# Will this change to a Trainium2 kernel pass its check?

The kernel runs 3 model parts in a row (ditxl, bertb, codegen350) on the 8 cores of one Trainium2 chip. It is written with Tile and Bass and kept as a source tree under src/, which a build step joins into one file. The check builds it, runs it in the instruction-level simulator with the race detector on, and compares the outputs with a reference. The source before the change passes.

## The change

~~~diff
--- a/src/bertb/layer.py
+++ b/src/bertb/layer.py
@@ -1,3 +1,4 @@
+from src.common.blocks import warm
 from src.common.order import steps
 from src.bertb import attn, loads, mlp, proj, qkv
 from src.codegen350 import loads as codegen, prep
@@ -14,10 +15,12 @@
     ditxl.y_send(c)
     qkv.residual(c)
     proj.pool(c)
-    prep.turn(c)
+    prep.turn(c, c.pool, 0, c.s.ct_pool)
+    prep.twice(c)
     mlp.pool(c)
     c.pool.wait_ge(c.s.tx, SENDS * c.pool.remote_dma_broadcast_local_sem_inc)
     qkv.pe(c)
+    warm(c, 8, c.a["bw_qkv"][:, 0, 0, 0:512])
     steps(c, PE, {"S": attn.scores_pe, "T": attn.turn_pe, "X": attn.mix_pe})
     proj.pe(c)
     mlp.up_pe(c)
@@ -25,6 +28,7 @@
     prep.keys_pe(c, range(0, 6))
     mlp.columns_pe(c)
     prep.keys_pe(c, range(6, 12))
+    warm(c, 20, c.a["ck"][:, 0:2, :, :].rearrange("p i h f -> p (i h f)"), bank=6)
     for m in range(6):
         attn.exp_act(c, m)
     mlp.up_act(c)
@@ -33,6 +37,7 @@
     steps(c, DVE, {"S": attn.max_dve, "T": attn.turn_dve, "X": attn.mix_dve})
     proj.dve(c)
     mlp.up_dve(c)
+    prep.turn(c, c.dve, 1, c.s.ct_dve)
     mlp.dve(c)
     prep.keys_out(c, prep.ON_DVE)
 
--- a/src/bertb/loads.py
+++ b/src/bertb/loads.py
@@ -10,10 +10,11 @@
 def early(c):
     w = {n: c.x[f"bertb_w_{n}"][:, :].rearrange("(k p) c -> p k c", p=128) for n in ("q", "k", "v", "o", "up")}
     c.sp.wait_ge(c.s.q_pe, 10)
+    c.sp.wait_ge(c.s.rx_mix, 2 * PER_SEND)
+    for i, n in enumerate("qkv"):
+        issue(c, AT[n], c.a["bw_qkv"][:, i, :, :], w[n])
     c.sp.wait_ge(c.s.m_pe, 3)
     c.sp.wait_ge(c.s.rx_h2c, PER_SEND)
-    for i, n in enumerate("qkv"):
-        issue(c, AT[n], c.a["bw_qkv"][:, i, :, :], w[n])
     issue(c, AT["o"], c.a["bw_o"][:], w["o"])
     issue(c, AT["up"], c.a["bw_up"][:], w["up"])
 def vectors(c):
--- a/src/bertb/mlp.py
+++ b/src/bertb/mlp.py
@@ -60,5 +60,6 @@
     norms.rstd(c, a["brstd"][:], a["bmv"][:, 1:2], EPS).then_inc(s.b_pool, 1)
     g.wait_ge(s.bd_dve, 5)
     exchange.gather(c, a["bxT3_all"][:], a["bxT3"][:], s.rx_x3)
+    g.wait_ge(s.rx_x3, exchange.PER_SEND)
     exchange.gather(c, a["by_all"][:], a["by"][:], s.rx_y1)
 
--- a/src/bertb/qkv.py
+++ b/src/bertb/qkv.py
@@ -57,7 +57,7 @@
     g.wait_ge(s.b_pool, 1)
     exchange.send(c, v_all(c)[:, :], a["bv"][:].rearrange("p h e -> p (h e)"), s.rx_v, repeat="R p f -> S (R p) f")
     g.wait_ge(s.rx_k, exchange.PER_SEND)
-    g.wait_ge(s.rx_v, exchange.PER_SEND)
+    g.wait_ge(s.bv_in, 16)
 def residual(c):
     a, g, s = c.a, c.pool, c.s
     g.wait_ge(*landed(c, AT["bbo"]))
--- a/src/codegen350/attn.py
+++ b/src/codegen350/attn.py
@@ -4,7 +4,6 @@
 from src.codegen350.config import B, GROUPS, HALF
 from src.codegen350.loads import AT
 from src.codegen350.prep import FILLS, ON_DVE
-from src.codegen350.qkv import heads
 ALU, AF, X = mybir.AluOpType, mybir.ActivationFunctionType, mybir.AxisListType
 def turned(c):
     return c.a.bank(4)[0:GROUPS, 0:256].rearrange("p (s j b) -> p s j b", s=2, j=2)
@@ -21,7 +20,7 @@
     last.then_inc(c.s.cs_pe, 1)
     pe.wait_ge(c.s.cj_dve, 3)
     for j in (0, 1):
-        last = pe.matmul(new(c)[:, j : j + 1], a["cprod"][:, j].rearrange("p h i -> p (h i)"), a["ones_f"][0:64, :], start=True, stop=True)
+        last = pe.matmul(new(c)[:, j : j + 1], a["cprod"][:, j].rearrange("p h i -> p (h i)"), a["ones_f"][:], start=True, stop=True)
     last.then_inc(c.s.cs_pe, 1)
     pe.wait_ge(c.s.cs_dve, 1)
     transposes(c.nc, a.bank(4)[0:GROUPS, 0:256], [a["cs"][:, s, :] for s in (0, 1)], a["id_f"]).then_inc(c.s.cs_pe, 1)
@@ -72,9 +71,7 @@
     last.then_inc(s.cv_pe, 1)
     pe.wait_ge(s.cs_dve, 5)
     rows = a["cnew_rows"][:].rearrange("p j i -> p (j i)")
-    for h in (0, 1):
-        last = pe.matmul(heads(a.bank(7)[0:64])[:, h, :], a["hsel"][:, 64 * h : 64 * h + 64], rows, start=True, stop=True)
-    last.then_inc(s.cv_pe, 1)
+    pe.matmul(a.bank(7)[:, 0:B], a["hsel"][:], rows, start=True, stop=True).then_inc(s.cv_pe, 1)
     pe.wait_ge(s.cv_dve, 1)
     for j in (0, 1):
         pe.wait_ge(*landed(c, AT[f"v{j}"]))
@@ -90,14 +87,18 @@
         last = v.tensor_copy(a["cpb"][at, :, :, j], back(c)[at])
     last.then_inc(s.cv_dve, 1)
     v.wait_ge(s.cv_pe, 2)
-    v.tensor_tensor(a["cnew_v"][:], heads(a.bank(7)[0:64]), a["cvn"][:], ALU.mult).then_inc(s.cv_dve, 1)
+    v.tensor_tensor(a["cnew_v"][:], a.bank(7)[:, 0:B], a["cvn"][:], ALU.mult).then_inc(s.cv_dve, 1)
     v.wait_ge(s.cv_pe, 3)
     v.drain()
     view = a.bank(0)[:, 0 : 4 * GROUPS].rearrange("p (h i s j) -> p s h j i", h=2, s=2, j=2)
     mix = a["cmixT"][:].rearrange("p h (j i) -> p h j i", j=2)
-    add = a["cnew_v"][:].rearrange("p h (j i) -> p h j i", j=2)
+    add = a["cnew_v"][:].rearrange("p (j i) -> p j i", j=2)
     for h in (0, 1):
-        v.tensor_tensor(mix[0:64, h], view[0:64, 0, h], add[:, h], ALU.add)
-        last = v.tensor_copy(mix[64:128, h], view[64:128, 1, h])
+        for half in (0, 1):
+            at = slice(64 * half, 64 * half + 64)
+            if half == h:
+                last = v.tensor_tensor(mix[at, h], view[at, half, h], add[at], ALU.add)
+            else:
+                last = v.tensor_copy(mix[at, h], view[at, half, h])
     last.then_inc(s.cv_dve, 1)
 
--- a/src/codegen350/loads.py
+++ b/src/codegen350/loads.py
@@ -2,7 +2,7 @@
 from src.common.stream import issue
 from src.bertb.loads import LOADS as BEFORE
 from src.codegen350.config import B, HALF
-NAMES = ["k0", "k1", "up", "down", "o0", "o1", "bd", "wq", "wk", "wv", "cos", "sin", "v0", "v1"]
+NAMES = ["k0", "k1", "cos", "sin", "wq", "wk", "wv", "up", "down", "o0", "o1", "bd", "v0", "v1"]
 AT = {n: BEFORE + i for i, n in enumerate(NAMES)}
 LOADS = BEFORE + len(NAMES)
 def cache(c, name, out, past):
@@ -11,19 +11,18 @@
         issue(c, AT[f"{name}{j}"], out[64 * j : 64 * j + 64].rearrange("p i h f -> p (i h) f"), src)
 def run(c):
     a, x, s = c.a, c.x, c.s
-    c.sp.wait_ge(s.bq_pe, 5)
+    c.sp.wait_ge(s.bs_pe, 1)
     cache(c, "k", a["ck"], x["codegen350_k_past"])
-    c.sp.wait_ge(s.bp_pe, 2)
+    c.sp.wait_ge(s.bp_pe, 3)
+    for n in ("cos", "sin"):
+        issue(c, AT[n], a[f"c{n}"][:], x[f"codegen350_{n}"][0, :].partition_broadcast(128))
+    for i, n in enumerate("qkv"):
+        issue(c, AT[f"w{n}"], a["cw"][:, i, :, :], x[f"codegen350_w_{n}"][:, :].rearrange("(k p) c -> p k c", p=128))
     issue(c, AT["up"], a["cw_up"][:], x["codegen350_w_up"][:, :].rearrange("(k p) c -> p k c", p=128))
     issue(c, AT["down"], a["cw_down"][:], x["codegen350_w_down"][:, :].rearrange("(k p) c -> p k c", p=128))
     for i in (0, 1):
         issue(c, AT[f"o{i}"], a["cw_o"][64 * i : 64 * i + 64, :, :], x["codegen350_w_o"][:, :].rearrange("(h e) c -> e h c", h=2))
     issue(c, AT["bd"], a["cbd"][:], x["codegen350_b_down"][:].partition_broadcast(B))
-    c.sp.wait_ge(s.bp_pe, 3)
-    for i, n in enumerate("qkv"):
-        issue(c, AT[f"w{n}"], a["cw"][:, i, :, :], x[f"codegen350_w_{n}"][:, :].rearrange("(k p) c -> p k c", p=128))
-    for n in ("cos", "sin"):
-        issue(c, AT[n], a[f"c{n}"][:], x[f"codegen350_{n}"][0, :].partition_broadcast(128))
     c.sp.wait_ge(s.bd_pe, 1)
     c.sp.wait_ge(s.rx_x3, PER_SEND)
     cache(c, "v", a["cv"], x["codegen350_v_past"])
--- a/src/codegen350/plan.py
+++ b/src/codegen350/plan.py
@@ -9,10 +9,10 @@
     "kt": [[("cw_up", (128, KT, 512), BF), ("cw_down", (128, HM, D), BF), ("cw_o", (128, 2, D), BF)]],
     "act": [[
         ("chT", (128, KT, B), BF), 
-        ("cqb", (128, 2, 2, HALF, 2), BF), ("cprod", (64, 2, 2, HALF), F32), ("cs", (128, 2, GROUPS), F32),
+        ("cqb", (128, 2, 2, HALF, 2), BF), ("cprod", (128, 2, 2, HALF), F32), ("cs", (128, 2, GROUPS), F32),
         ("cnmax", (GROUPS, 2), F32), ("cnew", (GROUPS, 2), F32), ("csum", (GROUPS, 2), F32), ("crinv", (GROUPS, 2), F32),
         ("cp", (GROUPS, 2, 2, 64), BF), ("cpb", (128, 2, GROUPS, 2), BF), ("cnew_rows", (GROUPS, 2, HALF), F32),
-        ("cnew_v", (64, 2, B), F32), ("cvn", (64, 2, B), F32), ("cmixT", (128, 2, B), BF), ("chidT", (128, HM, B), BF), ("cpart", (B, 8, 128), BF),
+        ("cnew_v", (128, B), F32), ("cvn", (128, B), F32), ("cmixT", (128, 2, B), BF), ("chidT", (128, HM, B), BF), ("cpart", (B, 8, 128), BF),
         ("crecv", (B, 8, 128), BF), ("cslice", (B, 128), F32), ("call", (B, 8, 128), F32), 
         ("cx", (B, D), F32), ("cy", (B, D), BF),
     ]],
--- a/src/codegen350/prep.py
+++ b/src/codegen350/prep.py
@@ -7,24 +7,25 @@
 FILLS = GROUPS // 8
 BANKS = (1, 2, 3, 4)
 ON_DVE = (7, 9, 11)
-def turn(c):
-    g, a = c.pool, c.a
-    for n in ("wq", "wk", "cos", "sin"):
-        g.wait_ge(*landed(c, AT[n]))
-    g.wait_ge(c.s.bu_pe, 3)
-    w = a["cw"][:, 0:2].rearrange("p w k (h e) -> p (w k h) e", h=2)[:, :, 0:32].rearrange("p n (i two) -> p n i two", two=2)
+def turn(c, engine, which, sem):
+    a = c.a
+    for n in ("cos", "sin", "wk" if which else "wq"):
+        engine.wait_ge(*landed(c, AT[n]))
+    engine.wait_ge(c.s.bu_pe, 3)
+    w = a["cw"][:, which].rearrange("p k (h e) -> p (k h) e", h=2)[:, :, 0:32].rearrange("p n (i two) -> p n i two", two=2)
     even, odd = w[:, :, :, 0], w[:, :, :, 1]
-    cos, sin = (a[t][:].unsqueeze(1).to_broadcast([128, 32, 16]) for t in ("ccos", "csin"))
-    t = a["crot"]
+    cos, sin = (a[t][:].unsqueeze(1).to_broadcast([128, 16, 16]) for t in ("ccos", "csin"))
+    t = a["crot"][:, :, 16 * which : 16 * which + 16]
     for i, (x, y) in enumerate(((even, cos), (odd, sin), (odd, cos), (even, sin))):
-        g.tensor_tensor(t[:, i], x, y, ALU.mult)
-    g.drain()
-    g.tensor_tensor(even, t[:, 0], t[:, 1], ALU.subtract)
-    g.tensor_tensor(odd, t[:, 2], t[:, 3], ALU.add)
-    g.drain()
+        engine.tensor_tensor(t[:, i], x, y, ALU.mult)
+    engine.drain()
+    engine.tensor_tensor(even, t[:, 0], t[:, 1], ALU.subtract)
+    engine.tensor_tensor(odd, t[:, 2], t[:, 3], ALU.add).then_inc(sem, 1)
+def twice(c):
+    c.pool.drain()
     for h in (0, 1):
         for s in (0, 1):
-            last = g.tensor_copy(a["cwq2"][:, h, :, 64 * s : 64 * s + 64], a["cw"][:, 0, :, 64 * h : 64 * h + 64])
+            last = c.pool.tensor_copy(c.a["cwq2"][:, h, :, 64 * s : 64 * s + 64], c.a["cw"][:, 0, :, 64 * h : 64 * h + 64])
     last.then_inc(c.s.ct_pool, 1)
 def done_with(c, n):
     return (c.s.ck_dve, ON_DVE.index(n) + 1) if n in ON_DVE else (c.s.ck_act, n + 1 - sum(m < n for m in ON_DVE))
--- a/src/codegen350/qkv.py
+++ b/src/codegen350/qkv.py
@@ -18,36 +18,38 @@
 def pe(c):
     a, pe = c.a, c.pe
     pe.wait_ge(*landed(c, AT["wv"]))
-    pe.wait_ge(c.s.ct_pool, 1)
+    pe.wait_ge(c.s.ct_pool, 2)
+    pe.wait_ge(c.s.ct_dve, 1)
     pe.wait_ge(c.s.cj_dve, 1)
-    q, kn, vn = heads(a.bank(0)), heads(a.bank(5)[0:64]), heads(a.bank(6)[0:64])
+    q, kn, vn = heads(a.bank(0)), a.bank(5)[:, 0:B], a.bank(6)[:, 0:B]
     for k in range(KT):
-        hT = a["chT"][:, k, :]
-        for h in (0, 1):
-            at = slice(64 * h, 64 * h + 64)
-            first, end = k == 0 and h == 0, k == KT - 1
-            pe.matmul(q[:, h, :], a["cwq2"][:, h, k, :], hT, start=first, stop=end, skip_group_check=True)
-            pe.matmul(kn[:, h, :], a["cw"][:, 1, k, at], hT, start=first, stop=end, skip_group_check=True)
-            last = pe.matmul(vn[:, h, :], a["cw"][:, 2, k, at], hT, start=first, stop=end, skip_group_check=True)
+        for out, w, opens in (
+            (q[:, 0, :], a["cwq2"][:, 0, k, :], True),
+            (kn, a["cw"][:, 1, k, :], True),
+            (q[:, 1, :], a["cwq2"][:, 1, k, :], False),
+            (vn, a["cw"][:, 2, k, :], True),
+        ):
+            last = pe.matmul(out, w, a["chT"][:, k, :], start=opens and k == 0, stop=k == KT - 1, skip_group_check=True)
     last.then_inc(c.s.cj_pe, 1)
 def pool(c):
-    c.pool.memset(c.a["cqb"][:], 0.0)
-    c.pool.memset(c.a["cpb"][:], 0.0).then_inc(c.s.ct_pool, 1)
+    for t in ("cqb", "cpb", "cprod"):
+        last = c.pool.memset(c.a[t][:], 0.0)
+    last.then_inc(c.s.ct_pool, 1)
 def dve(c):
     a, v = c.a, c.dve
-    q, kn = heads(a.bank(0)), heads(a.bank(5)[0:64])
+    q, kn = heads(a.bank(0)), a.bank(5)[:, 0:B]
     v.wait_ge(c.s.cj_pe, 1)
-    v.wait_ge(c.s.ct_pool, 2)
+    v.wait_ge(c.s.ct_pool, 3)
     for s in (0, 1):
         at = slice(64 * s, 64 * s + 64)
         last = v.tensor_scalar(a["cqb"][at, :, :, :, s], q[at].rearrange("p h (j i) -> p h j i", j=2), SCALE, None, op0=ALU.mult)
     last.then_inc(c.s.cj_dve, 1)
     v.drain()
-    prod = a["cprod"][:].rearrange("p j h i -> p h j i")
-    for h in (0, 1):
-        last = v.tensor_tensor(prod[:, h], halves(kn[:, h, :]), a["cqb"][0:64, h, :, :, 0], ALU.mult)
+    for s in (0, 1):
+        at = slice(64 * s, 64 * s + 64)
+        last = v.tensor_tensor(a["cprod"][at, :, s, :], halves(kn[at]), a["cqb"][at, s, :, :, s], ALU.mult)
     last.then_inc(c.s.cj_dve, 1)
 def act(c):
     c.act.wait_ge(c.s.cj_pe, 1)
-    c.act.copy(c.a["cvn"][:], heads(c.a.bank(6)[0:64])).then_inc(c.s.cj_act, 1)
+    c.act.copy(c.a["cvn"][:], c.a.bank(6)[:, 0:B]).then_inc(c.s.cj_act, 1)
 
--- a/src/common/blocks.py
+++ b/src/common/blocks.py
@@ -16,4 +16,7 @@
         for m, out in enumerate(outs):
             last = nc.tensor.matmul(out, lhsT(m, k), rhs(m, k), start=k == 0 and m == 0, stop=k == n_k - 1, skip_group_check=True)
     return last
+def warm(c, n, rhs, bank=0):
+    for _ in range(n):
+        c.pe.matmul(c.a.bank(bank)[:, 0 : rhs.shape[-1]], c.a["id_b"][:], rhs, start=True, stop=True)
 
--- a/src/ditxl/layer.py
+++ b/src/ditxl/layer.py
@@ -1,4 +1,5 @@
 from src.common import consts
+from src.common.blocks import warm
 from src.common.order import steps
 from src.bertb import loads as bertb
 from src.ditxl import attn, gates, ln1, loads, mlp, mod, proj, qkv
@@ -38,6 +39,7 @@
     mod.pack_pe(c)
     ln1.columns_pe(c)
     steps(c, ATTN_PE, {"Q": qkv.pair_pe, "V": qkv.value_pe, "S": attn.scores_pe, "T": attn.turn_pe, "M": mod.second_pe, "X": attn.mix_pe})
+    warm(c, 8, c.a["dw_qkv"][:, 0, :, :].rearrange("p w e -> p (w e)"))
     gates.pe(c, (6, 7))
     proj.pe(c)
     mlp.up_pe(c)
--- a/src/ditxl/mlp.py
+++ b/src/ditxl/mlp.py
@@ -1,5 +1,6 @@
 from concourse import mybir
 from src.common import exchange
+from src.common.blocks import warm
 from src.common.stream import landed
 from src.ditxl.config import CHUNK, COL_UP, HT, KT, MY_T
 from src.ditxl.loads import AT
@@ -16,6 +17,7 @@
     c.pe.wait_ge(*landed(c, AT["w_up"]))
     c.pe.wait_ge(c.s.p_dve, 7)
     c.pe.wait_ge(c.s.p_act, 2)
+    warm(c, 20, c.a["dw_up"][:, 0, 0:512])
     for piece, rx in enumerate((c.s.rx_h2a, c.s.rx_h2b, c.s.rx_h2c)):
         c.pe.wait_ge(rx, exchange.PER_SEND)
         if piece < 2:
~~~

## Review

The diff issues the bertb loads q, k and v into bw_qkv before the waits on m_pe and rx_h2c, and in bertb/layer.py warm(c, 8, ...) reads bw_qkv and warm(c, 20, ...) reads ck, while cw and crot get new writers. Where are bw_qkv, ck, cw, crot and the tiles ahead of them placed, and which lines read or write them?

~~~text
$ grep -rnE 'bw_qkv|"ck"|"cw"|"crot"|"ccos"|"csin"|"cwq2"|hsel|"bxT3|"dw_qkv"|"dw_up"|dmixT|"cv"' src
src/ditxl/proj.py:29:            last = c.pe.matmul(a.bank(1 + n)[0:MY_T, 0:CHUNK], a["dmixT"][:, tile(k)], a["dw_o"][:, k, at(n)], start=k == 0, stop=k == KT - 1)
src/ditxl/proj.py:64:    v.tensor_copy(a["dmixT"][:, 0 : 5 * MY_T], turned(c, 4, HALVES[0])).then_inc(s.p_dve, 1)
src/ditxl/proj.py:84:    c.act.copy(a["dmixT"][:, 5 * MY_T :], turned(c, 5, HALVES[1])).then_inc(s.p_act, 1)
src/ditxl/mlp.py:14:        w = c.a["dw_up"][:, k, 128 * m : 128 * m + HT[m]]
src/ditxl/plan.py:6:    "r3": [[("dw_qkv", (128, KT, 3, MY_E), BF)]],
src/ditxl/plan.py:8:    "r5": [[("dw_up", (128, KT, HID), BF), ("dw_down", (128, 5, D), BF)], [("dy_all", (MY_T, 8, D), BF)]],
src/ditxl/plan.py:23:        ("dmixT", (128, KT * MY_T), BF), ("dh2T", (128, KT * MY_T), BF),
src/ditxl/loads.py:39:        load(f"w{n}", a["dw_qkv"][:, :, "qkv".index(n), :], x[f"ditxl_w_{n}"][:, :].rearrange("(k p) c -> p k c", p=128))
src/ditxl/loads.py:49:    load("w_up", a["dw_up"][:], x["ditxl_w_up"][:, :].rearrange("(k p) c -> p k c", p=128))
src/ditxl/qkv.py:21:            w = c.a["dw_qkv"][:, k, which, E * h : E * h + E]
src/ditxl/qkv.py:44:        last = c.pe.matmul(ps, c.a["dhT"][:, k, 128 * t : 128 * t + 128], c.a["dw_qkv"][:, k, 2, :], start=k == 0, stop=k == KT - 1)
src/common/consts.py:9:        ("mask48", (96, 48), F32), ("hsel", (96, 128), F32), ("ones_f", (128, 1), F32), ("mhalf", (128, 2), F32),
src/common/consts.py:22:    for t in ("perm", "ones_b", "id_f", "ones_f", "shift", "hsel", "mask48"):
src/common/consts.py:28:    where(g, a["hsel"][:, 0:64], [[0, 64]], 47, -1, ALU.is_ge)
src/common/consts.py:29:    where(g, a["hsel"][:, 64:128], [[0, 64]], -48, 1, ALU.is_ge)
src/bertb/mlp.py:54:    v.tensor_copy(a["bxT3"][:], a.bank16(0)[:, 0 : KT * MY_T]).then_inc(s.bd_dve, 1)
src/bertb/mlp.py:62:    exchange.gather(c, a["bxT3_all"][:], a["bxT3"][:], s.rx_x3)
src/bertb/plan.py:6:    "r2": [[("bw_qkv", (128, 3, KT, D), BF)]],
src/bertb/plan.py:8:    "r4": [[("by_all", (MY_T, 8, D), BF), ("bxT3_all", (128, 8, KT * MY_T), BF)]],
src/bertb/plan.py:21:        ("by", (MY_T, D), BF), ("bxT3", (128, KT * MY_T), BF),
src/bertb/loads.py:16:        issue(c, AT[n], c.a["bw_qkv"][:, i, :, :], w[n])
src/bertb/qkv.py:21:    w = a["bw_qkv"]
src/codegen350/attn.py:76:        last = pe.matmul(heads(a.bank(7)[0:64])[:, h, :], a["hsel"][:, 64 * h : 64 * h + 64], rows, start=True, stop=True)
src/codegen350/attn.py:83:        last = pe.matmul(ps[:, g, :], a["cv"][:, g % HALF, g // HALF, :], a["cpb"][:, :, g, :], start=True, stop=True)
src/codegen350/plan.py:4:    "r1": [[("ckT", (128, GROUPS, 128), BF), ("crot", (128, 4, 32, 16), F32), ("cwq2", (128, 2, KT, 128), BF)]],
src/codegen350/plan.py:5:    "r2": [[("ck", (128, HALF, 2, 128), BF)]],
src/codegen350/plan.py:6:    "r3": [[("cw", (128, 3, KT, 128), BF), ("ccos", (128, 16), BF), ("csin", (128, 16), BF)]],
src/codegen350/plan.py:8:    "r6": [[("cv", (128, HALF, 2, 128), BF)]],
src/codegen350/loads.py:15:    cache(c, "k", a["ck"], x["codegen350_k_past"])
src/codegen350/loads.py:24:        issue(c, AT[f"w{n}"], a["cw"][:, i, :, :], x[f"codegen350_w_{n}"][:, :].rearrange("(k p) c -> p k c", p=128))
src/codegen350/loads.py:29:    cache(c, "v", a["cv"], x["codegen350_v_past"])
src/codegen350/qkv.py:16:        last = c.dve.tensor_scalar(halves(c.a["chT"][:, k, :]), c.a["bxT3_all"][:, 6:8, at : at + HALF], g, b, op0=ALU.mult, op1=ALU.add)
src/codegen350/qkv.py:29:            pe.matmul(q[:, h, :], a["cwq2"][:, h, k, :], hT, start=first, stop=end, skip_group_check=True)
src/codegen350/qkv.py:30:            pe.matmul(kn[:, h, :], a["cw"][:, 1, k, at], hT, start=first, stop=end, skip_group_check=True)
src/codegen350/qkv.py:31:            last = pe.matmul(vn[:, h, :], a["cw"][:, 2, k, at], hT, start=first, stop=end, skip_group_check=True)
src/codegen350/prep.py:15:    w = a["cw"][:, 0:2].rearrange("p w k (h e) -> p (w k h) e", h=2)[:, :, 0:32].rearrange("p n (i two) -> p n i two", two=2)
src/codegen350/prep.py:17:    cos, sin = (a[t][:].unsqueeze(1).to_broadcast([128, 32, 16]) for t in ("ccos", "csin"))
src/codegen350/prep.py:18:    t = a["crot"]
src/codegen350/prep.py:27:            last = g.tensor_copy(a["cwq2"][:, h, :, 64 * s : 64 * s + 64], a["cw"][:, 0, :, 64 * h : 64 * h + 64])
src/codegen350/prep.py:39:        ins = [c.a["ck"][:, (8 * n + i) % HALF, (8 * n + i) // HALF, :] for i in range(8)]
~~~

The grep showed bw_qkv and ck both in region r2, and cw, ccos and csin in r3 beside dw_qkv. The diff puts warm on bank 0 right after qkv.pe and starts the ck load on bs_pe 1 in place of bq_pe 5. Which banks does bertb/qkv.py fill and drain, and what do bq_pe, b_pool and rx_v guard there?

~~~text
$ cat -n src/bertb/qkv.py | sed -n '1,80p'
1	from concourse import mybir
2	from src.common import exchange
3	from src.common.arena import BF
4	from src.common.blocks import by_tiles, transposes
5	from src.common.stream import landed
6	from src.bertb.config import CHUNK, COL_K, COL_Q, D, E, HEADS, KT, MY_T, SCALE
7	from src.bertb.loads import AT
8	ALU = mybir.AluOpType
9	def columns(c, first, n):
10	    return c.a["cols"][:, first : first + n].unsqueeze(2).to_broadcast([128, n, MY_T])
11	def tiles(ap):
12	    return ap.rearrange("p (m t) -> p m t", t=MY_T)
13	def v_all(c):
14	    return c.a.dram("bv_dram", (8 * MY_T, HEADS * (E + 1)), BF)
15	def pe(c):
16	    a, s, pe = c.a, c.s, c.pe
17	    pe.wait_ge(s.f_dve, 2)
18	    x = a["dy"][0:MY_T, 0:D]
19	    transposes(c.nc, a.bank16(0)[:, 0 : KT * MY_T], [x[:, 128 * k : 128 * k + 128] for k in range(KT)], a["id_b"]).then_inc(s.bq_pe, 1)
20	    xT = [a["bxT"][:, MY_T * k : MY_T * k + MY_T] for k in range(KT)]
21	    w = a["bw_qkv"]
22	    def turned(which, bank):
23	        outs = [a.bank(bank)[:, MY_T * m : MY_T * m + MY_T] for m in range(KT)]
24	        by_tiles(c.nc, outs, lambda m, k: w[:, which, k, 128 * m : 128 * m + 128], lambda m, k: xT[k], KT).then_inc(s.bq_pe, 1)
25	    pe.wait_ge(*landed(c, AT["k"]))
26	    pe.wait_ge(s.bq_dve, 1)
27	    turned(1, 1)
28	    pe.wait_ge(*landed(c, AT["v"]))
29	    for n in (0, 1):
30	        for k in range(KT):
31	            last = pe.matmul(a.bank(3 + n)[0:MY_T, 0:CHUNK], xT[k], w[:, 2, k, CHUNK * n : CHUNK * n + CHUNK], start=k == 0, stop=k == KT - 1)
32	        last.then_inc(s.bq_pe, 1)
33	    pe.wait_ge(*landed(c, AT["q"]))
34	    turned(0, 2)
35	def dve(c):
36	    a, s, v = c.a, c.s, c.dve
37	    v.wait_ge(s.bq_pe, 1)
38	    v.tensor_copy(a["bxT"][:], a.bank16(0)[:, 0 : KT * MY_T]).then_inc(s.bq_dve, 1)
39	    v.wait_ge(s.bq_pe, 2)
40	    v.tensor_tensor(tiles(a["bkT"][:]), tiles(a.bank(1)[:, 0 : KT * MY_T]), columns(c, COL_K, KT), ALU.add).then_inc(s.bq_dve, 1)
41	    v.wait_ge(*landed(c, AT["bbv"]))
42	    for n in (0, 1):
43	        v.wait_ge(s.bq_pe, 3 + n)
44	        at = slice(CHUNK * n, CHUNK * n + CHUNK)
45	        ps, bias = (t.rearrange("p (h e) -> p h e", e=E) for t in (a.bank(3 + n)[0:MY_T, 0:CHUNK], a["bbv"][:, at]))
46	        v.tensor_tensor(a["bv"][:, 6 * n : 6 * n + 6, 0:E], ps, bias, ALU.add).then_inc(s.bq_dve, 1)
47	    v.wait_ge(s.bq_pe, 5)
48	    v.wait_ge(s.b_pool, 1)
49	    v.scalar_tensor_tensor(a["bqT"][:, :, 0:MY_T], tiles(a.bank(2)[:, 0 : KT * MY_T]), SCALE, columns(c, COL_Q, KT), op0=ALU.mult, op1=ALU.add).then_inc(s.bq_dve, 1)
50	def pool(c):
51	    a, s, g = c.a, c.s, c.pool
52	    g.memset(a["bqT"][:], 0.0)
53	    g.memset(a["bv"][:, :, E : E + 1], 1.0).then_inc(s.b_pool, 1)
54	    g.wait_ge(s.bq_dve, 2)
55	    exchange.gather(c, a["bkT_all"][:], a["bkT"][:], s.rx_k)
56	    g.wait_ge(s.bq_dve, 4)
57	    g.wait_ge(s.b_pool, 1)
58	    exchange.send(c, v_all(c)[:, :], a["bv"][:].rearrange("p h e -> p (h e)"), s.rx_v, repeat="R p f -> S (R p) f")
59	    g.wait_ge(s.rx_k, exchange.PER_SEND)
60	    g.wait_ge(s.rx_v, exchange.PER_SEND)
61	def residual(c):
62	    a, g, s = c.a, c.pool, c.s
63	    g.wait_ge(*landed(c, AT["bbo"]))
64	    g.tensor_tensor(a["bx1"][:], a["dy"][0:MY_T, 0:D], a["bbo"][:], ALU.add).then_inc(s.b_pool, 1)
65	def values_sp(c):
66	    c.sp.wait_ge(c.s.rx_v, exchange.PER_SEND)
67	    c.sp.dma_start(out=c.a["bv_all"][:], in_=v_all(c)[:, :].rearrange("(s p) (h e) -> p s h e", p=128, h=HEADS)).then_inc(c.s.bv_in, 16)
~~~

bank 0 is copied out by bq_dve 1, which PE awaits at line 26 ahead of warm, and every bw_qkv matmul precedes warm on PE; values_sp makes the bv_in increment on SP. What stands ahead of values_sp, codegen.run, prep.turn, mlp.dve and the warm of bank 6 on each engine?

~~~text
$ cat -n src/bertb/layer.py | sed -n '1,60p'
1	from src.common.order import steps
2	from src.bertb import attn, loads, mlp, proj, qkv
3	from src.codegen350 import loads as codegen, prep
4	from src.ditxl import mlp as ditxl
5	SENDS = 18
6	PE = "S0 S1 S2 S3 T0 S4 T1 S5 T2 X0 T3 T4 T5 X1"
7	DVE = "S0 S1 S2 T0 S3 T1 S4 T2 S5 T3 X0 T4 T5 X1"
8	def run(c):
9	    loads.vectors(c)
10	    qkv.values_sp(c)
11	    loads.late(c)
12	    codegen.run(c)
13	    qkv.pool(c)
14	    ditxl.y_send(c)
15	    qkv.residual(c)
16	    proj.pool(c)
17	    prep.turn(c)
18	    mlp.pool(c)
19	    c.pool.wait_ge(c.s.tx, SENDS * c.pool.remote_dma_broadcast_local_sem_inc)
20	    qkv.pe(c)
21	    steps(c, PE, {"S": attn.scores_pe, "T": attn.turn_pe, "X": attn.mix_pe})
22	    proj.pe(c)
23	    mlp.up_pe(c)
24	    mlp.down_pe(c)
25	    prep.keys_pe(c, range(0, 6))
26	    mlp.columns_pe(c)
27	    prep.keys_pe(c, range(6, 12))
28	    for m in range(6):
29	        attn.exp_act(c, m)
30	    mlp.up_act(c)
31	    prep.keys_out(c, (0, 1, 2, 3, 4, 5, 6, 8, 10))
32	    qkv.dve(c)
33	    steps(c, DVE, {"S": attn.max_dve, "T": attn.turn_dve, "X": attn.mix_dve})
34	    proj.dve(c)
35	    mlp.up_dve(c)
36	    mlp.dve(c)
37	    prep.keys_out(c, prep.ON_DVE)
~~~

layer.py answers: prep.turn runs on Pool after proj.pool and the new DVE half would run after mlp.up_dve, with codegen.run after loads.late on SP. The diff loads bw_qkv, ck and cw at other moments, so who else lies in r1, r2, r3 and what sizes do the bertb tiles have there?

~~~text
$ cat -n src/bertb/plan.py | sed -n '1,40p'
1	from src.common.arena import BF, F32
2	from src.bertb.config import D, E, HEADS, HM, KT, MY_T
3	VECTORS = ("bbv", "bbo", "bga", "bba", "bbd", "bgm", "bbm")
4	PLAN = {
5	    "r1": [[("bw_up", (128, KT, HM * 128), BF)]],
6	    "r2": [[("bw_qkv", (128, 3, KT, D), BF)]],
7	    "r3": [[("bw_o", (128, KT, D), BF)]],
8	    "r4": [[("by_all", (MY_T, 8, D), BF), ("bxT3_all", (128, 8, KT * MY_T), BF)]],
9	    "r6": [[("bw_down", (128, HM, D), BF)]],
10	    "kt": [[
11	        ("bkT_all", (128, 8, KT * MY_T), BF), ("bv_all", (128, 3, HEADS, E + 1), BF),
12	        ("bp", (128, 6, 384), BF), ("bpT", (128, 6, 384), BF), ("bmix", (MY_T, D), BF),
13	    ]],
14	    "act": [[
15	        ("dy_stays", (128, 1152), BF),
16	        ("bxT", (128, KT * MY_T), BF), ("bqT", (128, KT, 64), BF), ("bkT", (128, KT * MY_T), BF), ("bv", (MY_T, HEADS, E + 1), BF),
17	        ("bnmax", (128, 6), F32), ("brinv", (MY_T, HEADS), F32), ("bmixT", (128, KT * MY_T), BF),
18	        ("bx1", (MY_T, D), F32), ("bt", (MY_T, D), F32), ("bxn", (MY_T, D), BF), ("bx1T", (128, KT * MY_T), BF), ("bhidT", (128, HM * MY_T), BF),
19	        ("bst", (MY_T, 24), F32), ("bmv", (MY_T, 2), F32), ("brstd", (MY_T, 1), F32),
20	        *((n, (MY_T, D), BF) for n in VECTORS),
21	        ("by", (MY_T, D), BF), ("bxT3", (128, KT * MY_T), BF),
22	    ]],
23	}
~~~

The earlier grep placed bw_qkv in region r2 but did not show the ditxl, codegen350 or arena lists in full. Which tiles of each region are named across the plans?

~~~text
$ grep -rnE '"r[0-9]"|"kt"|"act"|def (wait_ge|landed|issue|bank|place|carve)|AT = |PER_SEND|wait_ge\(.*(q_pe|m_pe|rx_mix|rx_h2c|bv_in|bs_pe|bp_pe|bu_pe|ct_pool|cj_dve)' src
src/ditxl/proj.py:19:    c.pe.wait_ge(s.rx_mix, 2 * exchange.PER_SEND)
src/ditxl/mlp.py:20:        c.pe.wait_ge(rx, exchange.PER_SEND)
src/ditxl/mlp.py:84:    c.pe.wait_ge(c.s.rx_rs, 6 * exchange.PER_SEND)
src/ditxl/plan.py:4:    "r1": [[("dw_mod", (128, 6 * D), BF), ("dw_mod16", (16, 6 * D), BF)]],
src/ditxl/plan.py:5:    "r2": [[("dx", (128, 6, D), BF), ("dhT", (128, KT, T), BF)]],
src/ditxl/plan.py:6:    "r3": [[("dw_qkv", (128, KT, 3, MY_E), BF)]],
src/ditxl/plan.py:7:    "r4": [[("dw_o", (128, KT, D), BF)], [("drecv", (MY_T, 8, D), BF)]],
src/ditxl/plan.py:8:    "r5": [[("dw_up", (128, KT, HID), BF), ("dw_down", (128, 5, D), BF)], [("dy_all", (MY_T, 8, D), BF)]],
src/ditxl/plan.py:9:    "r6": [
src/ditxl/plan.py:13:    "kt": [[("dg_rep", (128, 18, MY_T), BF), ("dgap", (128, 576), BF),
src/ditxl/plan.py:15:    "act": [[
src/ditxl/mod.py:42:    c.dve.wait_ge(c.s.m_pe, 1)
src/ditxl/mod.py:49:    c.dve.wait_ge(c.s.m_pe, 2)
src/ditxl/mod.py:59:    v.wait_ge(rx, exchange.PER_SEND)
src/ditxl/mod.py:69:    c.dve.wait_ge(c.s.m_pe, 3)
src/ditxl/loads.py:7:AT = {n: i for i, n in enumerate(NAMES)}
src/ditxl/qkv.py:26:    (c.dve if which else c.act).wait_ge(c.s.q_pe, n + 1)
src/ditxl/qkv.py:47:    c.act.wait_ge(c.s.q_pe, 5 + t)
src/schedule.py:7:from src.common.exchange import PER_SEND
src/schedule.py:17:    with section(c, "bertb", late=[(c.s.rx_y, PER_SEND, "dy_all"), (c.s.rx_y1, PER_SEND, "by_all")]):
src/common/arena.py:6:SIZES = {"const": 8192, "r1": 36864, "r2": 27648, "r3": 9216, "r4": 20736, "r5": 21888, "r6": 36864, "act": 30720, "kt": 20480}
src/common/arena.py:41:    def bank(self, i, n=1):
src/common/arena.py:43:    def bank16(self, i, n=1):
src/common/stream.py:1:def landed(c, i):
src/common/stream.py:3:def issue(c, i, out, src):
src/common/order.py:12:        for n, engine in (("pe", c.pe), ("act", c.act), ("dve", c.dve), ("pool", c.pool)):
src/common/order.py:16:        for n in ("pe", "act", "dve", "pool"):
src/common/exchange.py:1:PER_SEND = 16
src/build.py:181:    def place(name):
src/bertb/proj.py:41:        v.wait_ge(s.bp_pe, half + 1)
src/bertb/proj.py:43:    v.wait_ge(s.bp_pe, 3)
src/bertb/proj.py:48:    v.wait_ge(s.bp_pe, 4)
src/bertb/mlp.py:20:        c.dve.wait_ge(c.s.bu_pe, i + 1)
src/bertb/attn.py:10:        c.pe.wait_ge(c.s.rx_k, exchange.PER_SEND)
src/bertb/attn.py:19:    c.dve.wait_ge(c.s.bs_pe, m + 1)
src/bertb/attn.py:37:        c.pe.wait_ge(c.s.bv_in, 16)
src/bertb/attn.py:46:    c.dve.wait_ge(c.s.bm_pe, half + 1)
src/bertb/plan.py:5:    "r1": [[("bw_up", (128, KT, HM * 128), BF)]],
src/bertb/plan.py:6:    "r2": [[("bw_qkv", (128, 3, KT, D), BF)]],
src/bertb/plan.py:7:    "r3": [[("bw_o", (128, KT, D), BF)]],
(82 lines in all)
~~~

arena.py line 6 gives r2 27648 bytes and ditxl/plan.py line 5 puts dx and dhT there, under the bw_qkv bytes that the diff loads without m_pe 3 and rx_h2c; the printed list had no r2 reader. Which lines read dx and dhT, and which use bank 0 where both ditxl warms would write?

~~~text
$ grep -rnE '"dx"|"dhT"|bank(16)?\(|q_pe|m_pe|ATTN_PE =|def (reduce|turned|second_pe|mix_pe|pe|pack_pe|scores_pe|turn_pe|pair_pe|value_pe)' src/ditxl
src/ditxl/gates.py:13:def pe(c, banks):
src/ditxl/gates.py:20:        ps = c.a.bank(banks[f % len(banks)])
src/ditxl/gates.py:28:        c.act.copy(out, c.a.bank(banks[f % len(banks)])[0:MY_T, 0:CHUNK]).then_inc(c.s.g_act, 1)
src/ditxl/proj.py:14:def turned(c, bank, ks):
src/ditxl/proj.py:15:    return c.a.bank16(bank)[:, 0 : MY_T * len(ks)]
src/ditxl/proj.py:16:def pe(c):
src/ditxl/proj.py:29:            last = c.pe.matmul(a.bank(1 + n)[0:MY_T, 0:CHUNK], a["dmixT"][:, tile(k)], a["dw_o"][:, k, at(n)], start=k == 0, stop=k == KT - 1)
src/ditxl/proj.py:36:            last = transposes(c.nc, piece_bank(c, n)[:, tile(i)], [t], a["perm"])
src/ditxl/proj.py:38:def piece_bank(c, n):
src/ditxl/proj.py:39:    return c.a.bank16(PIECES[n])[:, 0 : 3 * MY_T]
src/ditxl/proj.py:47:            last = c.act.activation(a["dh2T"][:, tile(k)], piece_bank(c, n)[:, tile(i)], AF.Identity, bias=bias, scale=gain)
src/ditxl/proj.py:49:            last = c.dve.tensor_scalar(a["dh2T"][:, tile(k)], piece_bank(c, n)[:, tile(i)], gain, bias, op0=ALU.mult, op1=ALU.add)
src/ditxl/proj.py:69:        v.tensor_tensor(a["dtmp"][:], a.bank(1 + n)[0:MY_T, 0:CHUNK], a["dgate2"][:, at(n)], ALU.mult)
src/ditxl/layer.py:6:ATTN_PE = "Q0 Q1 S0 S1 Q2 T0 S2 Q3 T1 S3 V0 V1 T2 S4 V2 V3 T3 S5 V4 V5 T4 S6 T5 S7 M X0 T6 S8 T7 S9 T8 S10 T9 S11 T10 T11 X1"
src/ditxl/layer.py:36:def pe(c):
src/ditxl/layer.py:45:    mlp.sum_pe(c)
src/ditxl/mlp.py:15:        return c.pe.matmul(c.a.bank(n % 8)[0 : HT[m], 0:CHUNK], w, h2[:, 4 * half : 4 * half + 4, k, :], start=k == 0, stop=k == KT - 1)
src/ditxl/mlp.py:35:        ps = c.a.bank(n % 8)[0 : HT[m], 0:CHUNK].rearrange("p (r c t) -> p r c t", r=4, c=6)
src/ditxl/mlp.py:50:            last = c.pe.matmul(c.a.bank(DOWN[q % 6])[:, 0:CHUNK], hid, c.a["dw_down"][:, m, at(n)], start=m == 0, stop=m == 4)
src/ditxl/mlp.py:57:            c.dve.tensor_copy(c.a["dsend"][:, piece, at(n)], c.a.bank(DOWN[q % 6])[:, 0:CHUNK]).then_inc(c.s.d_dve, 1)
src/ditxl/mlp.py:62:        c.act.copy(c.a["dsend"][:, piece, at(1)], c.a.bank(DOWN[q % 6])[:, 0:CHUNK]).then_inc(c.s.d_act, 1)
src/ditxl/mlp.py:81:def sum_pe(c):
src/ditxl/mlp.py:87:            last = c.pe.matmul(c.a.bank(2 + n)[0:MY_T, 0:CHUNK], c.a["id_b"][0:MY_T, 0:MY_T], c.a["drecv"][:, r, at(n)], start=r == 0, stop=r == 7)
src/ditxl/mlp.py:93:        c.dve.tensor_tensor(c.a["dtmp"][:], c.a.bank(2 + n)[0:MY_T, 0:CHUNK], c.a["dgate5"][:, at(n)], ALU.mult)
src/ditxl/attn.py:7:    return c.a.bank(2 * (n % 2), 2).rearrange("p (c s) -> p c s", c=2)[:, :, 0:CHUNK]
src/ditxl/attn.py:8:def scores_pe(c, n):
src/ditxl/attn.py:28:def turn_pe(c, n):
src/ditxl/attn.py:33:    transposes(c.nc, c.a.bank16(4 + n % 2)[:, 0:768], [p[:, 128 * s : 128 * s + 128] for s in range(6)], c.a["id_b"]).then_inc(c.s.t_pe, 1)
src/ditxl/attn.py:37:    src = c.a.bank16(4 + n % 2)[:, 0:768].rearrange("p (s t) -> p s t", s=6)
src/ditxl/attn.py:39:def mix_bank(c, half):
src/ditxl/attn.py:40:    return c.a.bank(6 + half)[0:MY_T, 0 : 4 * (E + 1)].rearrange("p (j e) -> p j e", j=4)
src/ditxl/attn.py:41:def mix_pe(c, h):
src/ditxl/attn.py:53:                out = c.a.bank(6 + half)[0:m, (E + 1) * j : (E + 1) * (j + 1)]
src/ditxl/attn.py:59:        ps, r = mix_bank(c, half), c.a["drinv"][:, 8 * h + 4 * half : 8 * h + 4 * half + 4]
src/ditxl/plan.py:5:    "r2": [[("dx", (128, 6, D), BF), ("dhT", (128, KT, T), BF)]],
src/ditxl/mod.py:25:    ps, a = c.a.bank(bank), c.a
src/ditxl/mod.py:30:    last.then_inc(c.s.m_pe, 1)
src/ditxl/mod.py:36:def pack_pe(c):
src/ditxl/mod.py:40:    transposes(c.nc, c.a.bank16(1)[:, 0:152], [c.a["rows"][:], c.a["rows2"][:]], c.a["id_b"]).then_inc(c.s.m_pe, 1)
src/ditxl/mod.py:42:    c.dve.wait_ge(c.s.m_pe, 1)
(66 lines in all)
~~~

attn.py line 7 puts ditxl scores on banks 0 to 3, and proj.py line 39 puts pieces on banks listed in PIECES; the dx and dhT readers were cut off that list. Which banks are the pieces, and do p_dve 7 and p_act 2 prove them read before the warm in mlp.py writes bank 0?

~~~text
$ cat -n src/ditxl/proj.py | sed -n '8,87p'
8	HALVES = (range(0, 5), range(5, KT))
9	PIECES = (6, 7, 4)
10	def at(n):
11	    return slice(CHUNK * n, CHUNK * n + CHUNK)
12	def tile(k):
13	    return slice(MY_T * k, MY_T * k + MY_T)
14	def turned(c, bank, ks):
15	    return c.a.bank16(bank)[:, 0 : MY_T * len(ks)]
16	def pe(c):
17	    a, s = c.a, c.s
18	    mix = a["dmix_all"][:].rearrange("p r f -> p (r f)")
19	    c.pe.wait_ge(s.rx_mix, 2 * exchange.PER_SEND)
20	    c.pe.wait_ge(s.t_ev, 12)
21	    for i, ks in enumerate(HALVES):
22	        transposes(c.nc, turned(c, 4 + i, ks), [mix[:, 128 * k : 128 * k + 128] for k in ks], a["id_b"]).then_inc(s.p_pe, 1)
23	    c.pe.wait_ge(s.s_exp, 12)
24	    c.pe.wait_ge(*landed(c, AT["wo"]))
25	    for n in range(3):
26	        for k in range(KT):
27	            if n == 0 and k in (0, 5):
28	                c.pe.wait_ge(s.p_act if k else s.p_dve, 1)
29	            last = c.pe.matmul(a.bank(1 + n)[0:MY_T, 0:CHUNK], a["dmixT"][:, tile(k)], a["dw_o"][:, k, at(n)], start=k == 0, stop=k == KT - 1)
30	        last.then_inc(s.p_pe, 1)
31	    c.pe.wait_ge(s.g_act, 6)
32	    for n in range(3):
33	        c.pe.wait_ge(s.p_dve, 3 + n)
34	        ins = [a["dxn2"][:, 128 * k : 128 * k + 128] for k in range(3 * n, 3 * n + 3)]
35	        for i, t in enumerate(ins):
36	            last = transposes(c.nc, piece_bank(c, n)[:, tile(i)], [t], a["perm"])
37	        last.then_inc(s.p_pe, 1)
38	def piece_bank(c, n):
39	    return c.a.bank16(PIECES[n])[:, 0 : 3 * MY_T]
40	def piece_out(c, n):
41	    a = c.a
42	    (c.act if n == 1 else c.dve).wait_ge(c.s.p_pe, 6 + n)
43	    for i in range(3):
44	        k = 3 * n + i
45	        gain, bias = a["dmod"][:, 36 + k : 37 + k], a["dmod"][:, 27 + k : 28 + k]
46	        if n == 1:
47	            last = c.act.activation(a["dh2T"][:, tile(k)], piece_bank(c, n)[:, tile(i)], AF.Identity, bias=bias, scale=gain)
48	        else:
49	            last = c.dve.tensor_scalar(a["dh2T"][:, tile(k)], piece_bank(c, n)[:, tile(i)], gain, bias, op0=ALU.mult, op1=ALU.add)
50	    last.then_inc(c.s.p_act if n == 1 else c.s.p_dve, 1)
51	def pool_residual(c):
52	    c.pool.wait_ge(c.s.g_act, 3)
53	    for n in ("bo", "own1", "own0"):
54	        c.pool.wait_ge(*landed(c, AT[n]))
55	    c.pool.tensor_tensor(c.a["dx1"][:], c.a["dgate2"][:], c.a["dbo"][:], ALU.mult)
56	    c.pool.drain()
57	    c.pool.tensor_tensor(c.a["dx1"][:], c.a["dx1"][:], c.a["dx_own"][:], ALU.add).then_inc(c.s.p_pool, 1)
58	def pool_rstd(c):
59	    c.pool.wait_ge(c.s.p_dve, 2)
60	    norms.rstd(c, c.a["drstd"][0:MY_T, 0:1], c.a["dmv"][0:MY_T, 0, 1:2], EPS).then_inc(c.s.p_pool, 1)
61	def dve(c):
62	    a, s, v = c.a, c.s, c.dve
63	    v.wait_ge(s.p_pe, 1)
64	    v.tensor_copy(a["dmixT"][:, 0 : 5 * MY_T], turned(c, 4, HALVES[0])).then_inc(s.p_dve, 1)
65	    v.wait_ge(s.p_pool, 1)
66	    st, mv = a["dst"][0:MY_T, 0, :], a["dmv"][0:MY_T, 0, :]
67	    for n in range(3):
68	        v.wait_ge(s.p_pe, 3 + n)
69	        v.tensor_tensor(a["dtmp"][:], a.bank(1 + n)[0:MY_T, 0:CHUNK], a["dgate2"][:, at(n)], ALU.mult)
70	        v.drain()
71	        v.tensor_tensor(a["dx1"][:, at(n)], a["dtmp"][:], a["dx1"][:, at(n)], ALU.add)
72	        v.drain()
73	        v.bn_stats(st[:, 6 * n : 6 * n + 6], a["dx1"][:, at(n)])
74	    v.drain()
75	    v.bn_aggr(mv, st).then_inc(s.p_dve, 1)
76	    v.wait_ge(s.p_pool, 2)
77	    for n in range(3):
78	        norms.shift_scale(c.nc, a["dxn2"][:, at(n)], a["dx1"][:, at(n)], mv[:, 0:1], a["drstd"][0:MY_T, 0:1]).then_inc(s.p_dve, 1)
79	    piece_out(c, 0)
80	    piece_out(c, 2)
81	def act(c):
82	    a, s = c.a, c.s
83	    c.act.wait_ge(s.p_pe, 2)
84	    c.act.copy(a["dmixT"][:, 5 * MY_T :], turned(c, 5, HALVES[1])).then_inc(s.p_act, 1)
85	    piece_out(c, 1)
86	def send(c):
87	    for n, (sem, count, rx) in enumerate(((c.s.p_dve, 6, c.s.rx_h2a), (c.s.p_act, 2, c.s.rx_h2b), (c.s.p_dve, 7, c.s.rx_h2c))):
~~~

Readers of dx and dhT were cut off the previous list, and the diff loads bw_qkv over both tiles. Which lines of src read dx and dhT, on which semaphores, and where is bw_qkv's early call placed?

~~~text
$ grep -rnE '\["dx"\]|\["dhT"\]|early\(|late\(|values_sp\(|section\(|then_inc\((c\.)?s\.(q_pe|bv_in|s_pe|bs_pe|rx_mix|b_pool|ct_pool)|s\.(rx_mix|rx_y1|rx_x3)\b|in_dx|def (landed|issue)' src
src/ditxl/proj.py:19:    c.pe.wait_ge(s.rx_mix, 2 * exchange.PER_SEND)
src/ditxl/layer.py:11:    bertb.early(c)
src/ditxl/attn.py:18:    last.then_inc(c.s.s_pe, 1)
src/ditxl/attn.py:67:    exchange.all_to_all(c, c.a["dmix_all"][:, :, at], c.a["dmix"][:, :, at], c.s.rx_mix)
src/ditxl/loads.py:14:        load(f"x{i}", a["dx"][:, i, :], x["ditxl_x"][128 * i : 128 * i + 128, :])
src/ditxl/qkv.py:22:            last = c.pe.matmul(ps, w, c.a["dhT"][:, k, CHUNK * i : CHUNK * i + CHUNK], start=k == 0, stop=k == KT - 1)
src/ditxl/qkv.py:23:    last.then_inc(c.s.q_pe, 1)
src/ditxl/qkv.py:44:        last = c.pe.matmul(ps, c.a["dhT"][:, k, 128 * t : 128 * t + 128], c.a["dw_qkv"][:, k, 2, :], start=k == 0, stop=k == KT - 1)
src/ditxl/qkv.py:45:    last.then_inc(c.s.q_pe, 1)
src/ditxl/ln1.py:14:    norms.stats(c.nc, c.a["dx"][:, i, :], 384, c.a["dst"][:, i, :], c.a["dmv"][:, i, :]).then_inc(c.s.l_dve, 1)
src/ditxl/ln1.py:22:    i, x = ORDER[n], c.a["dx"][:, ORDER[n], :]
src/ditxl/ln1.py:36:            last = transposes(c.nc, ps, [c.a["dx"][:, first + i, 128 * k : 128 * k + 128] for i in range(3)], c.a["id_b"])
src/ditxl/ln1.py:46:            out = c.a["dhT"][:, k, :].rearrange("p (o h i) -> p o h i", o=8, h=2)[:, :, half, :]
src/schedule.py:15:    with section(c, "ditxl"):
src/schedule.py:17:    with section(c, "bertb", late=[(c.s.rx_y, PER_SEND, "dy_all"), (c.s.rx_y1, PER_SEND, "by_all")]):
src/schedule.py:22:    with section(c, "codegen350"):
src/common/stream.py:1:def landed(c, i):
src/common/stream.py:3:def issue(c, i, out, src):
src/common/order.py:7:def section(c, name, late=()):
src/common/blocks.py:9:def accumulate(nc, out, pairs):
src/bertb/proj.py:57:    norms.rstd(c, a["brstd"][:], a["bmv"][:, 1:2], EPS).then_inc(s.b_pool, 1)
src/bertb/proj.py:67:    last.then_inc(s.b_pool, 1)
src/bertb/layer.py:10:    qkv.values_sp(c)
src/bertb/layer.py:11:    loads.late(c)
src/bertb/mlp.py:58:    norms.rstd(c, a["brstd"][:], a["bmv"][:, 1:2], EPS).then_inc(s.b_pool, 1)
src/bertb/mlp.py:60:    norms.rstd(c, a["brstd"][:], a["bmv"][:, 1:2], EPS).then_inc(s.b_pool, 1)
src/bertb/mlp.py:62:    exchange.gather(c, a["bxT3_all"][:], a["bxT3"][:], s.rx_x3)
src/bertb/mlp.py:63:    exchange.gather(c, a["by_all"][:], a["by"][:], s.rx_y1)
src/bertb/attn.py:17:    last.then_inc(c.s.bs_pe, 1)
src/bertb/loads.py:10:def early(c):
src/bertb/loads.py:22:def late(c):
src/bertb/qkv.py:53:    g.memset(a["bv"][:, :, E : E + 1], 1.0).then_inc(s.b_pool, 1)
src/bertb/qkv.py:64:    g.tensor_tensor(a["bx1"][:], a["dy"][0:MY_T, 0:D], a["bbo"][:], ALU.add).then_inc(s.b_pool, 1)
src/bertb/qkv.py:65:def values_sp(c):
src/bertb/qkv.py:67:    c.sp.dma_start(out=c.a["bv_all"][:], in_=v_all(c)[:, :].rearrange("(s p) (h e) -> p s h e", p=128, h=HEADS)).then_inc(c.s.bv_in, 16)
src/codegen350/mlp.py:25:    c.pe.wait_ge(c.s.rx_y1, exchange.PER_SEND)
src/codegen350/loads.py:28:    c.sp.wait_ge(s.rx_x3, PER_SEND)
src/codegen350/qkv.py:12:    c.dve.wait_ge(c.s.rx_x3, PER_SEND)
src/codegen350/qkv.py:35:    c.pool.memset(c.a["cpb"][:], 0.0).then_inc(c.s.ct_pool, 1)
src/codegen350/prep.py:28:    last.then_inc(c.s.ct_pool, 1)
~~~

PIECES is 6, 7, 4, and proj.py line 23 awaits s_exp 12 before mlp.up_pe, so the pieces do not use bank 0; dx is read in ln1.py alone among the printed lines. Pool would now await bv_in, made on SP after loads.vectors; what does SP wait on in early, vectors and late before values_sp and codegen.run?

~~~text
$ cat -n src/bertb/loads.py | sed -n '1,40p'
1	from src.common.exchange import PER_SEND
2	from src.common.stream import issue
3	from src.bertb.config import MY_T
4	from src.bertb.plan import VECTORS
5	from src.ditxl.loads import LOADS as BEFORE
6	NAMES = ["q", "k", "v", "o", "up", *VECTORS, "down"]
7	AT = {n: BEFORE + i for i, n in enumerate(NAMES)}
8	LOADS = BEFORE + len(NAMES)
9	KEYS = dict(zip(VECTORS, ("b_v", "b_o", "g_a", "b_a", "b_down", "g_m", "b_m")))
10	def early(c):
11	    w = {n: c.x[f"bertb_w_{n}"][:, :].rearrange("(k p) c -> p k c", p=128) for n in ("q", "k", "v", "o", "up")}
12	    c.sp.wait_ge(c.s.q_pe, 10)
13	    c.sp.wait_ge(c.s.m_pe, 3)
14	    c.sp.wait_ge(c.s.rx_h2c, PER_SEND)
15	    for i, n in enumerate("qkv"):
16	        issue(c, AT[n], c.a["bw_qkv"][:, i, :, :], w[n])
17	    issue(c, AT["o"], c.a["bw_o"][:], w["o"])
18	    issue(c, AT["up"], c.a["bw_up"][:], w["up"])
19	def vectors(c):
20	    for n in VECTORS:
21	        issue(c, AT[n], c.a[n][:], c.x[f"bertb_{KEYS[n]}"][:].partition_broadcast(MY_T))
22	def late(c):
23	    c.sp.wait_ge(c.s.rx_k, PER_SEND)
24	    issue(c, AT["down"], c.a["bw_down"][:], c.x["bertb_w_down"][:, :].rearrange("(k p) c -> p k c", p=128))
~~~

loads.py answers: vectors writes no wait of its own beside its calls of issue, whose body is not yet printed; values_sp names rx_v and late names rx_k, neither of them later Pool work. Still open is bank 0 at the first warm in ditxl/layer.py, since attn.py line 7 puts scores on banks 0 to 3. Does turn_pe wait for the readers of an even scores pair, and which counts rise there?

~~~text
$ cat -n src/ditxl/attn.py | sed -n '5,68p'
5	ALU = mybir.AluOpType
6	def two_banks(c, n):
7	    return c.a.bank(2 * (n % 2), 2).rearrange("p (c s) -> p c s", c=2)[:, :, 0:CHUNK]
8	def scores_pe(c, n):
9	    h, t = divmod(n, 6)
10	    if t == 0:
11	        c.pe.wait_ge(c.s.q_act, 2 + 2 * h)
12	        c.pe.wait_ge(c.s.q_dve, 2 + 2 * h)
13	    if n >= 2:
14	        c.pe.wait_ge(c.s.s_exp, n - 1)
15	    for i in (0, 1):
16	        q, k = c.a["dqk"][:, 0, h, 128 * t : 128 * t + 128], c.a["dqk"][:, 1, h, CHUNK * i : CHUNK * i + CHUNK]
17	        last = c.pe.matmul(two_banks(c, n)[:, i, :], q, k, start=True, stop=True)
18	    last.then_inc(c.s.s_pe, 1)
19	def max_dve(c, n):
20	    c.dve.wait_ge(c.s.s_pe, n + 1)
21	    softmax.minus_max(c.nc, c.a["dnmax"][:, n : n + 1], two_banks(c, n)).then_inc(c.s.s_max, 1)
22	def exp_act(c, n):
23	    c.act.wait_ge(c.s.s_max, n + 1)
24	    if n >= 4:
25	        c.act.wait_ge(c.s.t_pe, n - 3)
26	    out = c.a["dp"][:, n % 4, :].rearrange("p (c s) -> p c s", c=2)
27	    softmax.exp(c.nc, out, two_banks(c, n), c.a["dnmax"][:, n : n + 1]).then_inc(c.s.s_exp, 1)
28	def turn_pe(c, n):
29	    c.pe.wait_ge(c.s.s_exp, n + 1)
30	    if n >= 2:
31	        c.pe.wait_ge(c.s.t_ev, n - 1)
32	    p = c.a["dp"][:, n % 4, :]
33	    transposes(c.nc, c.a.bank16(4 + n % 2)[:, 0:768], [p[:, 128 * s : 128 * s + 128] for s in range(6)], c.a["id_b"]).then_inc(c.s.t_pe, 1)
34	def turn_dve(c, n):
35	    h, t = divmod(n, 6)
36	    c.dve.wait_ge(c.s.t_pe, n + 1)
37	    src = c.a.bank16(4 + n % 2)[:, 0:768].rearrange("p (s t) -> p s t", s=6)
38	    c.dve.tensor_copy(c.a["dpT"][:, h, :, 128 * t : 128 * t + 128], src).then_inc(c.s.t_ev, 1)
39	def mix_bank(c, half):
40	    return c.a.bank(6 + half)[0:MY_T, 0 : 4 * (E + 1)].rearrange("p (j e) -> p j e", j=4)
41	def mix_pe(c, h):
42	    c.pe.wait_ge(c.s.t_ev, 6 * h + 6)
43	    c.pe.wait_ge(c.s.q_pool, 7)
44	    for half in (0, 1):
45	        if h == 1:
46	            c.pe.wait_ge(c.s.v_dve, half + 1)
47	        elif half == 1:
48	            c.pe.wait_ge(c.s.m_dve, 5)
49	        for j in range(4):
50	            at = MY_T * (4 * half + j)
51	            m = min(128, 768 - at)
52	            for s in range(6):
53	                out = c.a.bank(6 + half)[0:m, (E + 1) * j : (E + 1) * (j + 1)]
54	                last = c.pe.matmul(out, c.a["dpT"][:, h, s, at : at + m], c.a["dv"][:, s, h, :], start=s == 0, stop=s == 5)
55	        last.then_inc(c.s.v_pe, 1)
56	def mix_dve(c, h):
57	    for half in (0, 1):
58	        c.dve.wait_ge(c.s.v_pe, 2 * h + half + 1)
59	        ps, r = mix_bank(c, half), c.a["drinv"][:, 8 * h + 4 * half : 8 * h + 4 * half + 4]
60	        c.dve.reciprocal(r, ps[:, :, E])
61	        c.dve.drain()
62	        out = c.a["dmix"][:, 4 * half : 4 * half + 4, E * h : E * h + E]
63	        c.dve.tensor_tensor(out, ps[:, :, 0:E], r.unsqueeze(2).to_broadcast([MY_T, 4, E]), ALU.mult).then_inc(c.s.v_dve, 1)
64	def mix_send(c, h):
65	    c.pool.wait_ge(c.s.v_dve, 2 * h + 2)
66	    at = slice(E * h, E * h + E)
67	    exchange.all_to_all(c, c.a["dmix_all"][:, :, at], c.a["dmix"][:, :, at], c.s.rx_mix)
~~~

The diff puts a warm on bank 6 after keys_pe and changes banks 5, 6 and 7, cprod, cnew_v, cvn, ct_pool counts and the load indices. Which lines use these banks in bertb and codegen350, wait on ct_pool, and how does stream.py name a load's semaphore?

~~~text
$ grep -rnE 'ct_pool|"cprod"|"cnew_v"|"cvn"|bertb/.*bank|bank(16)?\((5|6|7|[a-z]+[ )+])|BANKS|loaded|return \(?c\.s|return \(c|dma_start|def heads|def halves' src
src/ditxl/proj.py:15:    return c.a.bank16(bank)[:, 0 : MY_T * len(ks)]
src/ditxl/mlp.py:15:        return c.pe.matmul(c.a.bank(n % 8)[0 : HT[m], 0:CHUNK], w, h2[:, 4 * half : 4 * half + 4, k, :], start=k == 0, stop=k == KT - 1)
src/ditxl/mlp.py:35:        ps = c.a.bank(n % 8)[0 : HT[m], 0:CHUNK].rearrange("p (r c t) -> p r c t", r=4, c=6)
src/ditxl/attn.py:40:    return c.a.bank(6 + half)[0:MY_T, 0 : 4 * (E + 1)].rearrange("p (j e) -> p j e", j=4)
src/ditxl/attn.py:53:                out = c.a.bank(6 + half)[0:m, (E + 1) * j : (E + 1) * (j + 1)]
src/ditxl/mod.py:25:    ps, a = c.a.bank(bank), c.a
src/ditxl/mod.py:70:    c.dve.tensor_copy(c.a["dmod_part"][:, 18:54], c.a.bank(7)[:, 18:54]).then_inc(c.s.m_dve, 1)
src/ditxl/qkv.py:42:    ps = c.a.bank(6 + t % 2)[:, 0:MY_E]
src/ditxl/qkv.py:48:    c.act.copy(c.a["dv"][:, t, :, 0:E], c.a.bank(6 + t % 2)[:, 0:MY_E].rearrange("p (h e) -> p h e", h=2)).then_inc(c.s.q_act, 1)
src/ditxl/ln1.py:9:BANKS = (2, 3, 4, 5, 6, 7)
src/ditxl/ln1.py:34:            ps = c.a.bank16(BANKS[f % 6])[:, 512 * (g % 2) : 512 * (g % 2) + 384]
src/ditxl/ln1.py:45:            src = c.a.bank16(BANKS[f % 6])[:, 512 * (g % 2) : 512 * (g % 2) + 384].rearrange("p (o i) -> p o i", o=8)
src/schedule.py:20:    nc.sync.dma_start(out=y[384:768, :].rearrange("(r i) d -> i r d", i=48), in_=a["dy_all"][0:48, :, :])
src/schedule.py:21:    nc.sync.dma_start(out=y[0:384, :].rearrange("(r i) d -> i r d", i=48), in_=a["dy_all"][48:96, :, :])
src/schedule.py:24:    nc.sync.dma_start(out=outs[1][:, :].rearrange("(r i) d -> i r d", i=48), in_=a["by_all"][:])
src/schedule.py:25:    nc.sync.dma_start(out=outs[2][:, :], in_=a["cy"][:])
src/common/stream.py:7:    c.sp.dma_start(out=out, in_=src).then_inc(c.ring[i % r], 16)
src/build.py:83:        """scopes: the local names of the enclosing functions; top: whether n runs when the module is loaded."""
src/build.py:175:    def needs(a, b, seen):  # whether loading a needs b loaded first
src/bertb/proj.py:17:            last = c.pe.matmul(c.a.bank(bank)[rows, 0:CHUNK], l, r[:, at(n)], start=k == 0, stop=k == n_k - 1)
src/bertb/proj.py:24:        transposes(c.nc, a.bank16(5 + half)[:, 0:HALF], ins, a["id_b"]).then_inc(s.bp_pe, 1)
src/bertb/proj.py:35:        v.tensor_tensor(a["bx1"][:, at(n)], a.bank(bank)[rows, 0:CHUNK], a["bx1"][:, at(n)], ALU.add)
src/bertb/proj.py:42:        v.tensor_copy(a["bmixT"][:, HALF * half : HALF * half + HALF], a.bank16(5 + half)[:, 0:HALF]).then_inc(s.bp_dve, 1)
src/bertb/qkv.py:23:        outs = [a.bank(bank)[:, MY_T * m : MY_T * m + MY_T] for m in range(KT)]
src/bertb/qkv.py:67:    c.sp.dma_start(out=c.a["bv_all"][:], in_=v_all(c)[:, :].rearrange("(s p) (h e) -> p s h e", p=128, h=HEADS)).then_inc(c.s.bv_in, 16)
src/codegen350/mlp.py:15:    outs = [c.a.bank(7)[:, B * m : B * m + B] for m in range(HM)]
src/codegen350/mlp.py:21:        last = c.act.activation(c.a["chidT"][:, m, :], c.a.bank(7)[:, B * m : B * m + B], AF.Gelu_apprx_tanh, bias=bias)
src/codegen350/mlp.py:48:    ps = c.a.bank(6)[0:B, 0:128]
src/codegen350/mlp.py:67:    v.tensor_copy(a["cslice"][:], a.bank(6)[0:B, 0:128]).then_inc(s.cd_dve, 1)
src/codegen350/attn.py:12:    return c.a.bank(5)[0:GROUPS, 256:258]
src/codegen350/attn.py:24:        last = pe.matmul(new(c)[:, j : j + 1], a["cprod"][:, j].rearrange("p h i -> p (h i)"), a["ones_f"][0:64, :], start=True, stop=True)
src/codegen350/attn.py:65:    return c.a.bank16(6)[:, 0 : 2 * GROUPS].rearrange("p (s g) -> p s g", s=2)
src/codegen350/attn.py:76:        last = pe.matmul(heads(a.bank(7)[0:64])[:, h, :], a["hsel"][:, 64 * h : 64 * h + 64], rows, start=True, stop=True)
src/codegen350/attn.py:93:    v.tensor_tensor(a["cnew_v"][:], heads(a.bank(7)[0:64]), a["cvn"][:], ALU.mult).then_inc(s.cv_dve, 1)
src/codegen350/attn.py:98:    add = a["cnew_v"][:].rearrange("p h (j i) -> p h j i", j=2)
src/codegen350/plan.py:12:        ("cqb", (128, 2, 2, HALF, 2), BF), ("cprod", (64, 2, 2, HALF), F32), ("cs", (128, 2, GROUPS), F32),
src/codegen350/plan.py:15:        ("cnew_v", (64, 2, B), F32), ("cvn", (64, 2, B), F32), ("cmixT", (128, 2, B), BF), ("chidT", (128, HM, B), BF), ("cpart", (B, 8, 128), BF),
src/codegen350/qkv.py:7:def heads(ps):
src/codegen350/qkv.py:9:def halves(ap):
src/codegen350/qkv.py:21:    pe.wait_ge(c.s.ct_pool, 1)
(51 lines in all)
~~~

turn_pe answers: T10 awaits s_exp 11, the read of scores pair 0, so bank 0 is free at the first warm. stream.py line 7 puts loads on a shared ring by index, and the diff reorders indices and starts. What does issue wait on before reuse, and who increments bp_pe, bs_pe and ct_dve, or awaits ck's loads?

~~~text
$ grep -rnE '\bring\b|s\.bp_pe|bs_pe|ct_dve|landed\(c, AT\[f|s\.bp_dve|bv_in|rx_v\b|_pe\(c, \(|(accumulate|project|product)\(c' src
src/ditxl/ln1.py:13:    c.dve.wait_ge(*landed(c, AT[f"x{i}"]))
src/common/stream.py:2:    return c.ring[i % len(c.ring)], 16 * (i // len(c.ring) + 1)
src/common/stream.py:4:    r = len(c.ring)
src/common/stream.py:6:        c.sp.wait_ge(c.ring[i % r], 16 * (i // r))
src/common/stream.py:7:    c.sp.dma_start(out=out, in_=src).then_inc(c.ring[i % r], 16)
src/common/order.py:31:        self.ring = [getattr(self.s, f"load{i}") for i in range(24)]
src/bertb/proj.py:24:        transposes(c.nc, a.bank16(5 + half)[:, 0:HALF], ins, a["id_b"]).then_inc(s.bp_pe, 1)
src/bertb/proj.py:26:    c.pe.wait_ge(s.bp_dve, 2)
src/bertb/proj.py:28:    two_chunks(c, lhsTs, [a["bw_o"][:, k, :] for k in range(KT)], OUT).then_inc(s.bp_pe, 1)
src/bertb/proj.py:29:    c.pe.wait_ge(s.bp_dve, 4)
src/bertb/proj.py:30:    transposes(c.nc, a.bank16(1)[:, 0 : KT * MY_T], [a["bxn"][:, 128 * k : 128 * k + 128] for k in range(KT)], a["id_b"]).then_inc(s.bp_pe, 1)
src/bertb/proj.py:41:        v.wait_ge(s.bp_pe, half + 1)
src/bertb/proj.py:42:        v.tensor_copy(a["bmixT"][:, HALF * half : HALF * half + HALF], a.bank16(5 + half)[:, 0:HALF]).then_inc(s.bp_dve, 1)
src/bertb/proj.py:43:    v.wait_ge(s.bp_pe, 3)
src/bertb/proj.py:45:    add_rows(c, OUT, s.bp_dve, 1)
src/bertb/proj.py:47:    norms.shift_scale(c.nc, a["bxn"][:], a["bx1"][:], a["bmv"][:, 0:1], a["brstd"][:]).then_inc(s.bp_dve, 1)
src/bertb/proj.py:48:    v.wait_ge(s.bp_pe, 4)
src/bertb/proj.py:53:    last.then_inc(s.bp_dve, 1)
src/bertb/proj.py:56:    g.wait_ge(s.bp_dve, 3)
src/bertb/proj.py:61:    g.wait_ge(s.bp_dve, 4)
src/bertb/mlp.py:13:    c.pe.wait_ge(c.s.bp_dve, 5)
src/bertb/attn.py:17:    last.then_inc(c.s.bs_pe, 1)
src/bertb/attn.py:19:    c.dve.wait_ge(c.s.bs_pe, m + 1)
src/bertb/attn.py:37:        c.pe.wait_ge(c.s.bv_in, 16)
src/bertb/qkv.py:58:    exchange.send(c, v_all(c)[:, :], a["bv"][:].rearrange("p h e -> p (h e)"), s.rx_v, repeat="R p f -> S (R p) f")
src/bertb/qkv.py:60:    g.wait_ge(s.rx_v, exchange.PER_SEND)
src/bertb/qkv.py:66:    c.sp.wait_ge(c.s.rx_v, exchange.PER_SEND)
src/bertb/qkv.py:67:    c.sp.dma_start(out=c.a["bv_all"][:], in_=v_all(c)[:, :].rearrange("(s p) (h e) -> p s h e", p=128, h=HEADS)).then_inc(c.s.bv_in, 16)
src/codegen350/attn.py:80:        pe.wait_ge(*landed(c, AT[f"v{j}"]))
src/codegen350/loads.py:16:    c.sp.wait_ge(s.bp_pe, 2)
src/codegen350/loads.py:22:    c.sp.wait_ge(s.bp_pe, 3)
src/codegen350/prep.py:35:                c.pe.wait_ge(*landed(c, AT[f"k{j}"]))
~~~

The grep answers: issue awaits the previous lap of its slot on a ring of 24, bp_pe 3 follows both bw_o chunks, and bs_pe rises in bertb/attn.py line 17. It showed no ct_dve in the old source; prep.py line 35 awaits each k load on PE. Not opened: the bertb mlp banks and codegen350/layer code. Does the changed kernel pass the check?

## Verdict

1. bw_qkv loads lose m_pe 3 and rx_h2c. They overwrite dx and dhT in r2. The ditxl readers printed are ln1.py and qkv.py; ATTN_PE ends its Q and V steps with V5, which q_pe 10 covers. dx feeds dhT in ln1.py. Closed for dhT; for dx, likely by that chain.
2. ck overwrites bw_qkv in r2. bq_pe 5 would miss the new warm, but bs_pe 1 rises in scores_pe, after qkv.pe and warm on PE. Closed.
3. First ditxl warm, bank 0: T10 awaits s_exp 11, so scores pair 0 is read. The second follows s_exp 12; pieces lie on 6, 7, 4. In bertb, bq_dve 1 frees bank 0. Bank 6: bp_dve 2 covers the transposes; bertb mlp banks were not read, so open, likely safe.
4. cw overwrites bw_o in r3: bp_pe 3 follows both chunks at bertb/proj.py line 28. Closed.
5. Load indices follow the new issue order; stream.py awaits the earlier lap. Closed.
6. Pool awaits bv_in, which SP makes after rx_v; issue in vectors awaits at most earlier laps of the ring. No cycle.
7. ct_pool rises at turn, twice and memset, matching waits 2 and 3; ct_dve covers wk. Closed.
8. cprod is zeroed outside each head's half; cnew_v is added once per head, and the halves are likely summed by the doubled cw_o.
The weightiest risk, r2 reuse, comes out ordered.

Forecast: passes.

## The check

~~~text
tile_stack_ditxl_bertb_codegen350.py: 37 modules, 1602 lines
Relative error of output 0 in the simulator: 2.482e-03
Relative error of output 1 in the simulator: 4.501e-03
Relative error of output 2 in the simulator: 6.041e-03
1 passed
~~~

## What the pass rests on

The check passed, so the reuse of r2 held. It rests on the SP wait on bs_pe 1 before ck lands over bw_qkv, where the new warm reads. Does the race detector in the library judge by happens-before order or by the times at which accesses fall?

~~~text
$ grep -rnE 'RaceCondition|race_detect|happens.before|vector.?clock' lib/concourse
(library or docs, not printed)
~~~

Step 2 of the verdict rests on scores_pe coming after warm on PE, and a break would put the older count back. Which lines of the changed source now raise or await bq_pe and bs_pe, and do any other lines on SP order ck after the warm?

~~~text
$ grep -rnE '\bbq_pe|\bbs_pe|warm\(|sp\.wait_ge' src
src/ditxl/layer.py:42:    warm(c, 8, c.a["dw_qkv"][:, 0, :, :].rearrange("p w e -> p (w e)"))
src/ditxl/mlp.py:20:    warm(c, 20, c.a["dw_up"][:, 0, 0:512])
src/ditxl/loads.py:24:    c.sp.wait_ge(c.s.const, 1)
src/common/stream.py:6:        c.sp.wait_ge(c.ring[i % r], 16 * (i // r))
src/common/blocks.py:19:def warm(c, n, rhs, bank=0):
src/bertb/layer.py:23:    warm(c, 8, c.a["bw_qkv"][:, 0, 0, 0:512])
src/bertb/layer.py:31:    warm(c, 20, c.a["ck"][:, 0:2, :, :].rearrange("p i h f -> p (i h f)"), bank=6)
src/bertb/attn.py:17:    last.then_inc(c.s.bs_pe, 1)
src/bertb/attn.py:19:    c.dve.wait_ge(c.s.bs_pe, m + 1)
src/bertb/loads.py:12:    c.sp.wait_ge(c.s.q_pe, 10)
src/bertb/loads.py:13:    c.sp.wait_ge(c.s.rx_mix, 2 * PER_SEND)
src/bertb/loads.py:16:    c.sp.wait_ge(c.s.m_pe, 3)
src/bertb/loads.py:17:    c.sp.wait_ge(c.s.rx_h2c, PER_SEND)
src/bertb/loads.py:24:    c.sp.wait_ge(c.s.rx_k, PER_SEND)
src/bertb/qkv.py:19:    transposes(c.nc, a.bank16(0)[:, 0 : KT * MY_T], [x[:, 128 * k : 128 * k + 128] for k in range(KT)], a["id_b"]).then_inc(s.bq_pe, 1)
src/bertb/qkv.py:24:        by_tiles(c.nc, outs, lambda m, k: w[:, which, k, 128 * m : 128 * m + 128], lambda m, k: xT[k], KT).then_inc(s.bq_pe, 1)
src/bertb/qkv.py:32:        last.then_inc(s.bq_pe, 1)
src/bertb/qkv.py:37:    v.wait_ge(s.bq_pe, 1)
src/bertb/qkv.py:39:    v.wait_ge(s.bq_pe, 2)
src/bertb/qkv.py:43:        v.wait_ge(s.bq_pe, 3 + n)
src/bertb/qkv.py:47:    v.wait_ge(s.bq_pe, 5)
src/bertb/qkv.py:66:    c.sp.wait_ge(c.s.rx_v, exchange.PER_SEND)
src/codegen350/loads.py:14:    c.sp.wait_ge(s.bs_pe, 1)
src/codegen350/loads.py:16:    c.sp.wait_ge(s.bp_pe, 3)
src/codegen350/loads.py:26:    c.sp.wait_ge(s.bd_pe, 1)
src/codegen350/loads.py:27:    c.sp.wait_ge(s.rx_x3, PER_SEND)
~~~

The second grep answers: bs_pe rises in scores_pe alone, and on SP the wait at codegen350/loads.py line 14 is the one printed wait ahead of the ck load that follows the warm of bertb/layer.py line 23. The library search did not show how the race detector judges order. Does the kernel fail with bq_pe 5 in its place?

The wait on bs_pe 1 keeps the k cache loads into ck, which share r2 with bw_qkv, behind the eight warm matmuls that read bw_qkv. bq_pe 5 is raised by the q product, the last step of qkv.pe, ahead of those matmuls on PE. With bq_pe 5 nothing printed orders the DMA writes of ck after the warm reads, so the race detector should likely report RaceCondition on r2 between PE and the load queue.

~~~diff
--- a/src/codegen350/loads.py
+++ b/src/codegen350/loads.py
@@ -11,7 +11,7 @@
         issue(c, AT[f"{name}{j}"], out[64 * j : 64 * j + 64].rearrange("p i h f -> p (i h) f"), src)
 def run(c):
     a, x, s = c.a, c.x, c.s
-    c.sp.wait_ge(s.bs_pe, 1)
+    c.sp.wait_ge(s.bq_pe, 5)
     cache(c, "k", a["ck"], x["codegen350_k_past"])
     c.sp.wait_ge(s.bp_pe, 3)
     for n in ("cos", "sin"):
~~~

Data race: the race detector should raise RaceCondition in the run, for the DMA write of ck against the PE warm matmul's read of bw_qkv in r2.

~~~text
tile_stack_ditxl_bertb_codegen350.py: 37 modules, 1602 lines
E   concourse.bass_interp.WorkerRaceCondition: Worker process crashed during simulation: 1 (exit code 1), 2 (exit code 1), 3 (exit code 1), 4 (exit code 1), 5 (exit code 1), 6 (exit code 1), 7 (exit code 1), 8 (exit code 1)
E   Worker 1 raised bass_rust.RaceCondition: Single-core race (core 0)
E   WRITE(timed_kernel/ck_1669) without proper synchronization with prior op READ(timed_kernel/bw_qkv_165) which is PE instruction #875, but this WRITE is only synchronized with PE instructions through #867. The current op is SDMA packets on HWDGE queue of SP (qSPDynamicHW) engines 0,1,2,3,4,5,6,7,8,9,10,11,12,13,14,15 (#51 on engine 0).
E   Prior Instruction I-1884 :  PE Matmult out=[dt.float32@psum_set:[[4096, 128], [1, 512]]] in=[dt.bfloat16@timed_kernel/bw_qkv_165_set:[[13824, 128], [1, 512]], dt.bfloat16@timed_kernel/id_b_183_set:[[128, 128], [1, 128]]] start_tensor_calc=True stop_tensor_calc=True tile_size=(128, 128) tile_position=(0, 0)  layer=timed_kernel
E   Current Instruction I-1671 :  SP DMACopy wait:S[k_load2]>=32 out=[dt.bfloat16@timed_kernel/ck_1669_set:[[12288, 64], [128, 96], [1, 128]]] in=[dt.bfloat16@codegen350_k_past_set:[[128, 64], [8192, 96], [1, 128]]] queue=qSPDynamicHW mode=Copy oob_is_err=True cce_op=AluOpType.bypass single_packet=False ant_dge_precooked=False  update:S[k_load2]+=16 layer=timed_kernel
E   Prior READ AP: PhysicalAccessPattern(ap=[[13824, 128], [1, 512]], offset=0, dtype=dt.bfloat16, dynamic_ap_info=None, memref='timed_kernel/bw_qkv_165', memsetref='timed_kernel/bw_qkv_165_set', shape_register=None, bass_ap=None)
E   Current WRITE AP: PhysicalAccessPattern(ap=[[12288, 64], [128, 96], [1, 128]], offset=0, dtype=dt.bfloat16, dynamic_ap_info=None, memref='timed_kernel/ck_1669', memsetref='timed_kernel/ck_1669_set', shape_register=None, bass_ap=None)
E   Shadow view of prior READ:1387
E   Shadow view of current WRITE:1790
E   Prior Instruction Traceback:
E     File "test_sim_stack_ditxl_bertb_codegen350.py", line 1161, in test_tile_stack_ditxl_bertb_codegen350
E       _rtest()
E     File "test_sim_stack_ditxl_bertb_codegen350.py", line 867, in test_tile_stack_ditxl_bertb_codegen350
E       _ret = tile_stack_ditxl_bertb_codegen350_kernel(tc, ins, outs)
E     File "src/main.py:7, in tile_stack_ditxl_bertb_codegen350_kernel
E       schedule__program(tc, ins, outs)
E     File "src/schedule.py:18, in schedule__program
E       bertb_layer__run(c)
E     File "src/bertb/layer.py:23, in bertb_layer__run
E       common_blocks__warm(c, 8, c.a["bw_qkv"][:, 0, 0, 0:512])
E     File "src/common/blocks.py:21, in common_blocks__warm
E       c.pe.matmul(c.a.bank(bank)[:, 0 : rhs.shape[-1]], c.a["id_b"][:], rhs, start=True, stop=True)
E   Current Instruction Traceback:
E     File "test_sim_stack_ditxl_bertb_codegen350.py", line 1161, in test_tile_stack_ditxl_bertb_codegen350
E       _rtest()
E     File "test_sim_stack_ditxl_bertb_codegen350.py", line 867, in test_tile_stack_ditxl_bertb_codegen350
E       _ret = tile_stack_ditxl_bertb_codegen350_kernel(tc, ins, outs)
E     File "src/main.py:7, in tile_stack_ditxl_bertb_codegen350_kernel
E       schedule__program(tc, ins, outs)
E     File "src/schedule.py:18, in schedule__program
E       bertb_layer__run(c)
E     File "src/bertb/layer.py:13, in bertb_layer__run
E       codegen350_loads__run(c)
E     File "src/codegen350/loads.py:15, in codegen350_loads__run
E       codegen350_loads__cache(c, "k", a["ck"], x["codegen350_k_past"])
E     File "src/codegen350/loads.py:11, in codegen350_loads__cache
E       common_stream__issue(c, codegen350_loads__AT[f"{name}{j}"], out[64 * j : 64 * j + 64].rearrange("p i h f -> p (i h) f"), src)
E     File "src/common/stream.py:7, in common_stream__issue
E       c.sp.dma_start(out=out, in_=src).then_inc(c.ring[i % r], 16)
E   caused by RuntimeError: in instruction I-1671: OpDebugInfo(OpDebugInfoData { op_name: None, tensorizer_id: None, filename: Some("tile_stack_ditxl_bertb_codegen350.py"), lineno: Some(314), bass_funcname: Some("common_stream__issue"), kernel_name: Some("test_tile_stack_ditxl_bertb_codegen350:timed_kernel"), 
E   (The other workers' errors are in this exception's `raised`, and on stderr.)
1 failed
~~~

## Why

In src/codegen350/plan.py and src/bertb/plan.py, ck and bw_qkv both lie in r2. In src/bertb/layer.py the change adds eight warm matmuls on PE after qkv.pe, and these read bw_qkv. In src/codegen350/loads.py it moves the SP wait before the ck load from bq_pe 5, raised by the q product, to bs_pe 1, raised on PE after those matmuls. With bs_pe 1 the check passed. With only bq_pe 5 put back, worker 1 raised RaceCondition: the ck write was synchronized with PE through #867, while the warm read was #875. The runs isolate this wait; they do not separately test the earlier bw_qkv loads, the other warms or ct_dve. In these runs the ck load held where the awaited PE increment came no earlier than the last bw_qkv read, and failed where such reads followed it.

Read before the verdict: src/bertb/qkv.py:1-80, src/bertb/layer.py:1-60, src/bertb/plan.py:1-40, src/ditxl/proj.py:8-87, src/bertb/loads.py:1-40, src/ditxl/attn.py:5-68.
